# Will this change to a Trainium2 kernel pass its check?

The kernel runs 3 model parts in a row (ast, sdxl, stablelm) on the 8 cores of one Trainium2 chip. It is written with Tile and Bass and kept as a source tree under src/, which a build step joins into one file. The check builds it, runs it in the instruction-level simulator with the race detector on, and compares the outputs with a reference. The source before the change passes.

## The change

~~~diff
--- a/src/ast/attention.py
+++ b/src/ast/attention.py
@@ -27,7 +27,7 @@
     outs = [env.tile(f"a{i}.mu{u}") for u in range(3)]
     with Section(env, f"a{i}_attention") as s:
         banks = Banks(env)
-        s.warm(banks.flat(3), cfg.WARM)
+        s.warm(banks.flat(3), cfg.WARM[i])
         made, columns = {}, [slice(j * PART, (j + 1) * PART) for j in range(3)]
         jobs = [Job(weight, columns[j], bank, lambda token, j=j: made.update({j: token})) for j, bank in enumerate((4, 6, 2))]
         products.run(s, banks, source.group, jobs, source.rounds(), begun=env.stream.signal)
--- a/src/ast/config.py
+++ b/src/ast/config.py
@@ -4,7 +4,7 @@
 COLS = WIDTH // PART
 WHOLE = 1
 HIDDEN = 3072 // CORES // PART
-WARM, WARM_UP, WARM_OUT, WARM_NORM, WARM_SUM = 18, 24, 6, 10, 8
+WARM, WARM_UP, WARM_OUT, WARM_NORM, WARM_SUM = (12, 0), 13, 6, 8, 8
 GATHER_WAVES = 3
 EPS = "eps5"
 PAIR, ALL = ("core_a", "core_b"), ("core_a", "core_b", "hbm")
--- a/src/sdxl/config.py
+++ b/src/sdxl/config.py
@@ -6,7 +6,7 @@
 WHOLE = 2
 MINE = (WHOLE + 1) * HEAD
 HIDDEN = 5120 // CORES // PART
-WARM, WARM_UP, WARM_OUT, WARM_NORM, WARM_SUM = 18, 24, 6, 10, 8
+WARM, WARM_UP, WARM_OUT, WARM_NORM, WARM_SUM = 15, 15, 6, 8, 8
 GATHER_WAVES = 5
 EPS = "eps5"
 PAIR, ALL = ("core_a", "core_b"), ("core_a", "core_b", "hbm")
--- a/src/stablelm/attention.py
+++ b/src/stablelm/attention.py
@@ -20,8 +20,8 @@
         banks = Banks(env)
         s.warm(banks.flat(0), cfg.WARM)
         work = Projection(s, banks, cols, Gathered(env, "l", cfg.COLS, cfg.GATHER_WAVES))
-        work.products()
         heads = Heads(s, banks, work.ready, outs)
+        work.run([lambda i=i: heads.scores(i) for i in range(cfg.HEADS)])
         heads.run()
 def send(env):
     env.exchange.gather([(env.tile(f"l.mall{j}")[:], env.tile(f"l.m{j}")[:]) for j in range(BLOCKS)])
--- a/src/stablelm/causal.py
+++ b/src/stablelm/causal.py
@@ -19,15 +19,18 @@
         out = self.banks.flat(bank)[:size, : at + size]
         q, k = self.env.tile("q")[:, i, at : at + size], self.env.tile("k")[:, i, : at + size]
         made = self.masked(out, q, k, at, 0, (self.ready["q", i], self.ready["k", i], *self.banks.needs(bank)))
-        neg = self.work("neg", i)[:size, b : b + 1]
+        neg = self.least_of(i, b)[:size]
         self.least[i] = s.do("dve", self.env.nc.vector.tensor_reduce, out=neg, in_=out, axis=AXIS.X, op=ALU.max, negate=True, needs=(made,))
         self.banks.release(bank, 1, self.least[i])
+    def least_of(self, i, b):
+        column = i % 2 * len(ROWS) + b
+        return self.env.tile(f"neg{i // 2}")[:, column : column + 1]
     def turn(self, i):
         s, bank = self.s, 6 + i % 2
         row, needs = self.banks.flat(bank)[:1, :N], (self.least[i], *self.banks.needs(bank))
         for b, (at, size) in enumerate(ROWS):
-            turned = s.matmul(row[:, at : at + size], self.work("neg", i)[:size, b : b + 1], self.ident[:size, :size], needs=needs, mark=b == len(ROWS) - 1)
-        self.row[i] = s.do("act", self.env.nc.scalar.copy, self.env.tile("q")[HEAD : HEAD + 1, i, :N], row, needs=(turned,))
+            turned = s.matmul(row[:, at : at + size], self.least_of(i, b)[:size], self.ident[:size, :size], needs=needs, mark=b == len(ROWS) - 1)
+        self.row[i] = s.do("dve", self.env.nc.vector.tensor_copy, self.env.tile("q")[HEAD : HEAD + 1, i, :N], row, needs=(turned,))
         self.banks.release(bank, 1, self.row[i])
     def place(self, i, b):
         first = 2 + i % 2 * 2
@@ -57,24 +60,20 @@
         inverse = s.do("act", nc.scalar.activation, rinv, rinv, ACT.Exp, scale=-1.0, needs=(log,))
         self.mixed[i] = s.do("dve", nc.vector.tensor_tensor, out=self.outs[i], in0=sums[:HEAD, :N], in1=rinv, op=ALU.mult, needs=(inverse,))
         self.banks.release(6 + i % 2, 1, self.mixed[i], inverse)
-    def ahead(self, i, *blocks):
-        if i < len(self.outs):
-            for b in blocks:
-                self.score(i, b)
-    def follow(self, i):
-        self.ahead(i + 1, 0)
-        self.turn(i)
-        self.ahead(i + 1, 1)
+    def scores(self, i):
+        for b in range(len(ROWS)):
+            self.score(i, b)
     def run(self):
-        self.ahead(0, 0, 1, 2)
-        self.follow(0)
-        for i in range(len(self.outs)):
+        n = len(self.outs)
+        self.turn(0)
+        self.turn(1)
+        for i in range(n):
             self.weigh(i)
+            if i + 2 < n:
+                self.turn(i + 2)
             if i:
+                self.sum(i - 1)
                 self.divide(i - 1)
-            self.ahead(i + 1, 2)
-            self.sum(i)
-            if i + 1 < len(self.outs):
-                self.follow(i + 1)
-        self.divide(len(self.outs) - 1)
+        self.sum(n - 1)
+        self.divide(n - 1)
 
--- a/src/stablelm/project.py
+++ b/src/stablelm/project.py
@@ -10,42 +10,54 @@
     def __init__(self, s, banks, cols, source):
         self.s, self.env, self.banks, self.cols, self.source = s, s.env, banks, cols, source
         self.ready = {}
-    def products(self):
-        weight, depth = self.env.tile("l.wqkv"), cfg.COLS
-        for part in (range(depth // 2), range(depth // 2, depth)):
-            for bank, (kind, j) in enumerate(ORDER):
-                at = "kqv".index(kind) * cfg.MINE + j * PART
-                pairs = [(weight[:, k, at : at + PART], self.source.tokens(k, slice(0, SPAN))) for k in part]
-                end = part.stop == depth
-                made = self.s.accumulate(self.banks.flat(bank)[:, :WIDE], pairs, (), part.start == 0, end, end)
-                if end:
-                    self.last = made
-                    (self.values if kind == "v" else self.rotate)(kind, j, bank, made)
+    def run(self, scores):
+        *most, final = self.source.rounds()
+        for part in most:
+            for bank in range(len(ORDER)):
+                self.product(bank, part, part is most[0], False)
+        later = {4: [scores[0]], 5: [scores[1]], 6: scores[2:]}
+        for bank, (kind, j) in enumerate(ORDER):
+            made = self.product(bank, final, False, True)
+            follow = self.values(j, bank, made) if kind == "v" else self.rotate(kind, j, bank, made)
+            later.setdefault(bank + 1, []).insert(0, follow)
+            for call in later.get(bank, ()):
+                call()
+        for call in later[len(ORDER)]:
+            call()
+    def product(self, bank, part, begin, end):
+        kind, j = ORDER[bank]
+        at, weight = "kqv".index(kind) * cfg.MINE + j * PART, self.env.tile("l.wqkv")
+        pairs = [(weight[:, k, at : at + PART], self.source.tokens(k, slice(0, SPAN))) for k in part]
+        return self.s.accumulate(self.banks.flat(bank)[:, :WIDE], pairs, (), begin, end, end)
     def rotate(self, kind, j, bank, made):
         s, env, nc, n = self.s, self.env, self.env.nc, cfg.TOKENS
         flat, straight, crossed = (env.tile(f"l.{name}{bank}") for name in ("flat", "straight", "crossed"))
         bias, scale = (self.cols.col("b_k", j), 1.0) if kind == "k" else (env.tile("l.qbias")[:, j : j + 1], SCALE)
         out = s.do("act", nc.scalar.activation, flat[:], self.banks.flat(bank)[:, :n], ACT.Identity, bias=bias, scale=scale, needs=(made,))
         self.banks.release(bank, 1, out)
-        other = 6 + bank % 2
-        swapped = s.matmul(self.banks.flat(other)[:, :n], env.tile("l.rotate")[:], flat[:], needs=(out, *self.banks.needs(other)), mark=True)
-        cross = s.do("dve", nc.vector.tensor_tensor, out=crossed[:], in0=self.banks.flat(other)[:, :n], in1=env.tile("l.sin")[:], op=ALU.mult, needs=(swapped,))
-        self.banks.release(other, 1, cross)
         along = s.do("pool", nc.gpsimd.tensor_tensor, out=straight[:], in0=flat[:], in1=env.tile("l.cos")[:], op=ALU.mult, needs=(out,))
-        for i, (engine, queue) in enumerate((("dve", nc.vector), ("pool", nc.gpsimd))):
-            rows, slot = slice(i * HEAD, (i + 1) * HEAD), 2 * j + i
-            token = s.do(engine, queue.tensor_tensor, out=env.tile(kind)[:HEAD, slot, :n], in0=straight[rows, :], in1=crossed[rows, :], op=ALU.add, needs=(along, cross))
-            self.ready[kind, slot] = token
-    def values(self, kind, j, bank, made):
+        def follow():
+            other = 6 + bank % 2
+            swapped = s.matmul(self.banks.flat(other)[:, :n], env.tile("l.rotate")[:], flat[:], needs=(out, *self.banks.needs(other)), mark=True)
+            cross = s.do("dve", nc.vector.tensor_tensor, out=crossed[:], in0=self.banks.flat(other)[:, :n], in1=env.tile("l.sin")[:], op=ALU.mult, needs=(swapped,))
+            self.banks.release(other, 1, cross)
+            for i, (engine, queue) in enumerate((("dve", nc.vector), ("pool", nc.gpsimd))):
+                rows, slot = slice(i * HEAD, (i + 1) * HEAD), 2 * j + i
+                token = s.do(engine, queue.tensor_tensor, out=env.tile(kind)[:HEAD, slot, :n], in0=straight[rows, :], in1=crossed[rows, :], op=ALU.add, needs=(along, cross))
+                self.ready[kind, slot] = token
+        return follow
+    def values(self, j, bank, made):
         s, env, nc, n = self.s, self.env, self.env.nc, cfg.TOKENS
         vt, out = env.tile(f"vt{j}")[:, :n], self.banks.flat(bank)[:, : len(ROWS) * PART].rearrange("p (b c) -> p b c", c=PART)
         flat = s.do("act", nc.scalar.activation, vt, self.banks.flat(bank)[:, :n], ACT.Identity, bias=self.cols.col("b_v", j), needs=(made,))
-        for b, (at, size) in enumerate(ROWS):
-            turned = s.matmul(out[:size, b, :], vt[:, at : at + size], env.tile("ident")[:], needs=(flat,), mark=b == len(ROWS) - 1)
-        whole = cfg.TOKENS // PART
-        for size, part in ((PART, slice(0, whole)), (cfg.TOKENS % PART, slice(whole, whole + 1))):
-            dst = env.tile("v")[:size, part, 2 * j : 2 * j + 2, :HEAD]
-            token = s.do("act", nc.scalar.copy, dst, out[:size, part, :].rearrange("p b (n e) -> p b n e", e=HEAD), needs=(turned,))
-        self.ready["v", j] = token
-        self.banks.release(bank, 1, token)
+        def follow():
+            for b, (at, size) in enumerate(ROWS):
+                turned = s.matmul(out[:size, b, :], vt[:, at : at + size], env.tile("ident")[:], needs=(flat,), mark=b == len(ROWS) - 1)
+            whole = cfg.TOKENS // PART
+            for size, part in ((PART, slice(0, whole)), (cfg.TOKENS % PART, slice(whole, whole + 1))):
+                dst = env.tile("v")[:size, part, 2 * j : 2 * j + 2, :HEAD]
+                token = s.do("act", nc.scalar.copy, dst, out[:size, part, :].rearrange("p b (n e) -> p b n e", e=HEAD), needs=(turned,))
+            self.ready["v", j] = token
+            self.banks.release(bank, 1, token)
+        return follow
 
~~~

## Review

The diff rewrites the head loop of src/stablelm/causal.py and moves scores into the projection, so the neg tiles and the tokens kept in least and row are made in another order. Which banks do score, place, weigh, sum and divide use, and what does each wait for?

~~~text
$ cat -n src/stablelm/causal.py | sed -n '1,80p'
1	from src.common.shapes import ACT, ALU, AXIS, HEAD, PART
2	from src.stablelm import config as cfg
3	from src.stablelm.plan import ROWS
4	N = cfg.TOKENS
5	LATE = 256
6	class Heads:
7	    def __init__(self, s, banks, ready, outs):
8	        self.s, self.env, self.banks, self.ready, self.outs = s, s.env, banks, ready, outs
9	        self.mask, self.ident = s.env.tile("l.mask"), s.env.tile("ident")
10	        self.least, self.row, self.weighed, self.summed, self.mixed = {}, {}, {}, {}, {}
11	    def work(self, name, i):
12	        return self.env.tile(f"{name}{i % 2}")
13	    def masked(self, out, lhs, rhs, at, kind, needs):
14	        size = out.shape[0]
15	        self.s.matmul(out, lhs, rhs, True, False, needs)
16	        return self.s.matmul(out[:, at : at + size], self.ident[:size, :size], self.mask[:size, kind, :size], False, True, mark=True)
17	    def score(self, i, b):
18	        s, (at, size), bank = self.s, ROWS[b], b % 2
19	        out = self.banks.flat(bank)[:size, : at + size]
20	        q, k = self.env.tile("q")[:, i, at : at + size], self.env.tile("k")[:, i, : at + size]
21	        made = self.masked(out, q, k, at, 0, (self.ready["q", i], self.ready["k", i], *self.banks.needs(bank)))
22	        neg = self.work("neg", i)[:size, b : b + 1]
23	        self.least[i] = s.do("dve", self.env.nc.vector.tensor_reduce, out=neg, in_=out, axis=AXIS.X, op=ALU.max, negate=True, needs=(made,))
24	        self.banks.release(bank, 1, self.least[i])
25	    def turn(self, i):
26	        s, bank = self.s, 6 + i % 2
27	        row, needs = self.banks.flat(bank)[:1, :N], (self.least[i], *self.banks.needs(bank))
28	        for b, (at, size) in enumerate(ROWS):
29	            turned = s.matmul(row[:, at : at + size], self.work("neg", i)[:size, b : b + 1], self.ident[:size, :size], needs=needs, mark=b == len(ROWS) - 1)
30	        self.row[i] = s.do("act", self.env.nc.scalar.copy, self.env.tile("q")[HEAD : HEAD + 1, i, :N], row, needs=(turned,))
31	        self.banks.release(bank, 1, self.row[i])
32	    def place(self, i, b):
33	        first = 2 + i % 2 * 2
34	        return (first, 0) if b == 0 else (first + 1, (b - 1) * LATE)
35	    def weigh(self, i):
36	        s, weights, outs, made = self.s, self.work("weights", i), [], []
37	        for b, (at, size) in enumerate(ROWS):
38	            bank, column = self.place(i, b)
39	            outs.append(self.banks.flat(bank)[:size, column : column + N - at])
40	            needs = (self.row[i], *(self.banks.needs(bank) if column == 0 else ()))
41	            made.append(self.masked(outs[b], self.env.tile("k")[:, i, at : at + size], self.env.tile("q")[:, i, at:N], 0, 1, needs))
42	        for b, (at, size) in enumerate(ROWS):
43	            needs = (made[0] if b == 0 else made[-1], self.summed.get(i - 2))
44	            token = s.do("act", self.env.nc.scalar.activation, weights[:size, b, at:N], outs[b], ACT.Exp, needs=needs)
45	            self.weighed[i, b] = token
46	        for b in range(len(ROWS)):
47	            self.banks.release(self.place(i, b)[0], 1, token)
48	    def sum(self, i):
49	        s, weights, bank = self.s, self.work("weights", i), 6 + i % 2
50	        for b, (at, size) in enumerate(ROWS):
51	            needs = (self.weighed[i, b], self.ready["v", i // 2], *(self.banks.needs(bank) if b == 0 else ()))
52	            last = b == len(ROWS) - 1
53	            self.summed[i] = s.matmul(self.banks.flat(bank)[:, at:N], self.env.tile("v")[:size, b, i, :], weights[:size, b, at:N], b == 0, last, needs, last)
54	    def divide(self, i):
55	        s, nc, rinv, sums = self.s, self.env.nc, self.work("rinv", i)[:, :N], self.banks.flat(6 + i % 2)
56	        log = s.do("act", nc.scalar.activation, rinv, sums[HEAD:, :N], ACT.Ln, needs=(self.summed[i], self.mixed.get(i - 2)))
57	        inverse = s.do("act", nc.scalar.activation, rinv, rinv, ACT.Exp, scale=-1.0, needs=(log,))
58	        self.mixed[i] = s.do("dve", nc.vector.tensor_tensor, out=self.outs[i], in0=sums[:HEAD, :N], in1=rinv, op=ALU.mult, needs=(inverse,))
59	        self.banks.release(6 + i % 2, 1, self.mixed[i], inverse)
60	    def ahead(self, i, *blocks):
61	        if i < len(self.outs):
62	            for b in blocks:
63	                self.score(i, b)
64	    def follow(self, i):
65	        self.ahead(i + 1, 0)
66	        self.turn(i)
67	        self.ahead(i + 1, 1)
68	    def run(self):
69	        self.ahead(0, 0, 1, 2)
70	        self.follow(0)
71	        for i in range(len(self.outs)):
72	            self.weigh(i)
73	            if i:
74	                self.divide(i - 1)
75	            self.ahead(i + 1, 2)
76	            self.sum(i)
77	            if i + 1 < len(self.outs):
78	                self.follow(i + 1)
79	        self.divide(len(self.outs) - 1)
~~~

score uses banks 0 and 1, masked writes the bank its caller hands it (0 and 1 from score, 2 to 5 from weigh), turn, sum and divide use banks 6 and 7, and weigh uses place, banks 2 to 5. The diff's least_of needs tiles neg0 upward with a column up to i % 2 * len(ROWS) + b. How are neg, ROWS, ORDER, HEADS and WARM set in src/stablelm, and who else names them?

~~~text
$ grep -rnE 'neg|ROWS\b|ORDER|HEADS|WARM|SPAN|WIDE\b|rounds|MINE|COLS|GATHER_WAVES|TOKENS =' src/stablelm
src/stablelm/config.py:3:COLS = WIDTH // PART
src/stablelm/config.py:4:TOKENS = 320
src/stablelm/config.py:6:HEADS = 32 // CORES
src/stablelm/config.py:7:MINE = HEADS * HEAD
src/stablelm/config.py:9:WARM = 16
src/stablelm/config.py:10:GATHER_WAVES = 4
src/stablelm/causal.py:3:from src.stablelm.plan import ROWS
src/stablelm/causal.py:18:        s, (at, size), bank = self.s, ROWS[b], b % 2
src/stablelm/causal.py:22:        neg = self.work("neg", i)[:size, b : b + 1]
src/stablelm/causal.py:23:        self.least[i] = s.do("dve", self.env.nc.vector.tensor_reduce, out=neg, in_=out, axis=AXIS.X, op=ALU.max, negate=True, needs=(made,))
src/stablelm/causal.py:28:        for b, (at, size) in enumerate(ROWS):
src/stablelm/causal.py:29:            turned = s.matmul(row[:, at : at + size], self.work("neg", i)[:size, b : b + 1], self.ident[:size, :size], needs=needs, mark=b == len(ROWS) - 1)
src/stablelm/causal.py:37:        for b, (at, size) in enumerate(ROWS):
src/stablelm/causal.py:42:        for b, (at, size) in enumerate(ROWS):
src/stablelm/causal.py:46:        for b in range(len(ROWS)):
src/stablelm/causal.py:50:        for b, (at, size) in enumerate(ROWS):
src/stablelm/causal.py:52:            last = b == len(ROWS) - 1
src/stablelm/project.py:4:from src.stablelm.plan import ROWS
src/stablelm/project.py:5:SPAN = -(-cfg.TOKENS // cfg.SENT)
src/stablelm/project.py:6:WIDE = SPAN * cfg.SENT
src/stablelm/project.py:7:BLOCKS = cfg.MINE // PART
src/stablelm/project.py:8:ORDER = (("k", 0), ("q", 0), ("k", 1), ("q", 1), ("v", 0), ("v", 1))
src/stablelm/project.py:14:        weight, depth = self.env.tile("l.wqkv"), cfg.COLS
src/stablelm/project.py:16:            for bank, (kind, j) in enumerate(ORDER):
src/stablelm/project.py:17:                at = "kqv".index(kind) * cfg.MINE + j * PART
src/stablelm/project.py:18:                pairs = [(weight[:, k, at : at + PART], self.source.tokens(k, slice(0, SPAN))) for k in part]
src/stablelm/project.py:20:                made = self.s.accumulate(self.banks.flat(bank)[:, :WIDE], pairs, (), part.start == 0, end, end)
src/stablelm/project.py:41:        vt, out = env.tile(f"vt{j}")[:, :n], self.banks.flat(bank)[:, : len(ROWS) * PART].rearrange("p (b c) -> p b c", c=PART)
src/stablelm/project.py:43:        for b, (at, size) in enumerate(ROWS):
src/stablelm/project.py:44:            turned = s.matmul(out[:size, b, :], vt[:, at : at + size], env.tile("ident")[:], needs=(flat,), mark=b == len(ROWS) - 1)
src/stablelm/plan.py:5:COLUMNS = 2 * cfg.COLS + 6
src/stablelm/plan.py:6:ROWS = blocks(cfg.TOKENS, PART)
src/stablelm/plan.py:7:MEETINGS = [(b, r, at - cfg.SENT * r) for b, (at, size) in enumerate(ROWS) for r in range(CORES) if -size < at - cfg.SENT * r < cfg.SENT]
src/stablelm/plan.py:12:        Buffer("l.angles", [PART, 2, len(ROWS), cfg.TURNED // 2], BF16, "l.vectors", "l.tables"),
src/stablelm/plan.py:29:        *gathered.buffers("l", cfg.COLS, cfg.GATHER_WAVES, cfg.SENT, "s.sum", "l.qkv", "s.down"),
src/stablelm/plan.py:30:        Buffer("l.wqkv", [PART, cfg.COLS, 3 * cfg.MINE], BF16, "s.up", "l.qkv"),
src/stablelm/plan.py:31:        Buffer("l.wo", [PART, cfg.COLS, cfg.MINE], BF16, "s.up", "l.out"),
src/stablelm/plan.py:35:        *(Buffer(f"l.m{i}", [PART, cfg.TOKENS], BF16, "l.qkv", "l.out") for i in range(cfg.MINE // PART)),
src/stablelm/plan.py:36:        *(Buffer(f"l.mall{i}", [PART, CORES, cfg.TOKENS], BF16, "l.attn", "l.out") for i in range(cfg.MINE // PART)),
src/stablelm/plan.py:37:        *(Buffer(f"l.y{b}", [PART, cfg.MINE], BF16, "l.out", "l.end") for b, _ in enumerate(ROWS)),
(56 lines in all)
~~~

config.py:6 gives 4 heads, so the changed least_of asks for neg0 and neg1; ORDER is printed at project.py:8; the list was cut at 40 of 56 lines, and none of the printed lines sets the neg tiles. From plan.py:6: how are neg, q, k, l.flat, l.straight, l.crossed and vt placed, with which widths and phases?

~~~text
$ cat -n src/stablelm/plan.py | sed -n '1,75p'
1	from src.common import columns, gathered
2	from src.common.arena import Buffer
3	from src.common.shapes import BF16, CORES, F32, PART, SHARD, blocks
4	from src.stablelm import config as cfg
5	COLUMNS = 2 * cfg.COLS + 6
6	ROWS = blocks(cfg.TOKENS, PART)
7	MEETINGS = [(b, r, at - cfg.SENT * r) for b, (at, size) in enumerate(ROWS) for r in range(CORES) if -size < at - cfg.SENT * r < cfg.SENT]
8	EARLIEST = -min(start for _, _, start in MEETINGS)
9	WINDOW = EARLIEST + max(start for _, _, start in MEETINGS)
10	def tables():
11	    return [
12	        Buffer("l.angles", [PART, 2, len(ROWS), cfg.TURNED // 2], BF16, "l.vectors", "l.tables"),
13	        Buffer("l.turned", [cfg.TURNED // 2, 2, cfg.TOKENS], BF16, "l.tables", "l.tables"),
14	        Buffer("l.raw", [PART, 2 * PART + 2], F32, "l.vectors", "l.tables"),
15	        Buffer("l.masks", [PART, 2, PART], F32, "l.vectors", "l.tables"),
16	        Buffer("l.pick", [cfg.TURNED // 2, PART], BF16, "l.tables", "l.tables"),
17	        Buffer("l.rotate", [PART, PART], BF16, "l.tables", "l.qkv"),
18	        Buffer("l.mask", [PART, 2, PART], BF16, "l.tables", "l.qkv"),
19	        Buffer("l.odd.raw", [SHARD, WINDOW + PART], F32, "l.vectors", "l.tables"),
20	        Buffer("l.odd", [SHARD, WINDOW + PART], BF16, "l.tables", "l.out"),
21	        Buffer("l.cos", [PART, cfg.TOKENS], F32, "l.tables", "l.qkv"),
22	        Buffer("l.sin", [PART, cfg.TOKENS], F32, "l.tables", "l.qkv"),
23	    ]
24	def buffers():
25	    return [
26	        *columns.buffers("l", COLUMNS, "l.vectors", "l.vectors", "l.qkv"),
27	        *tables(),
28	        Buffer("l.n", [SHARD, cfg.WIDTH], BF16, "s.sum", "l.norm"),
29	        *gathered.buffers("l", cfg.COLS, cfg.GATHER_WAVES, cfg.SENT, "s.sum", "l.qkv", "s.down"),
30	        Buffer("l.wqkv", [PART, cfg.COLS, 3 * cfg.MINE], BF16, "s.up", "l.qkv"),
31	        Buffer("l.wo", [PART, cfg.COLS, cfg.MINE], BF16, "s.up", "l.out"),
32	        *(Buffer(f"l.flat{i}", [PART, cfg.TOKENS], BF16, "l.qkv", "l.qkv") for i in range(4)),
33	        *(Buffer(f"l.{n}{i}", [PART, cfg.TOKENS], F32, "l.qkv", "l.qkv") for i in range(4) for n in ("straight", "crossed")),
34	        Buffer("l.qbias", [PART, 2], F32, "l.tables", "l.qkv"),
35	        *(Buffer(f"l.m{i}", [PART, cfg.TOKENS], BF16, "l.qkv", "l.out") for i in range(cfg.MINE // PART)),
36	        *(Buffer(f"l.mall{i}", [PART, CORES, cfg.TOKENS], BF16, "l.attn", "l.out") for i in range(cfg.MINE // PART)),
37	        *(Buffer(f"l.y{b}", [PART, cfg.MINE], BF16, "l.out", "l.end") for b, _ in enumerate(ROWS)),
38	        *(Buffer(f"l.yall{b}", [PART, CORES, cfg.MINE], BF16, "l.out", "l.end") for b, _ in enumerate(ROWS)),
39	    ]
~~~

plan.py:32-33 gives a flat, straight and crossed tile to each of projections 0 to 3, all in phase l.qkv, but neg, q, k and vt are not set in those lines. From the names in least_of and score: where in src/ are neg, q, k, v, vt, weights and rinv set, who else uses cfg.WARM, and where is rounds defined?

~~~text
$ grep -rnE 'neg\b|"neg|vt|rinv|cfg\.WARM\b|def rounds|def units|rounds\(|"weights|neg\{|"q"|"ident"' src
src/sdxl/cross.py:32:    q, neg, per = env.tile("s.cq"), env.tile("s.cneg"), 512 // cfg.MEM
src/sdxl/cross.py:39:        negated_max(env, neg[:, first : first + len(some)], scores[:SHARD, : len(some), :], AXIS.X)
src/sdxl/cross.py:44:            env.nc.tensor.matmul(row[:1, m // PER, at : at + SHARD], lhsT=neg[:, o * PAIRS + m : o * PAIRS + m + 1], rhs=env.tile("ident")[:SHARD, :SHARD], start=True, stop=True)
src/sdxl/cross.py:55:    nc, weights, rinv, mixed = env.nc, env.tile("s.cp"), env.tile("s.crinv"), env.tile("s.cmix")
src/sdxl/cross.py:62:        inverse = rinv[:, first : first + 2 * PER].rearrange("p (i j) -> p i j", i=2)[:, :, :, None]
src/sdxl/cross.py:71:            nc.tensor.transpose(turned[:, j, :], flat[:, at : at + PART], env.tile("ident")[:SHARD, :SHARD])
src/sdxl/config.py:14:    **{f"sdxl_w_{n}": (None, PAIR) for n in ("q", "k", "v", "ck", "cv")},
src/sdxl/plan.py:27:        Buffer("s.cneg", [SHARD, 2 * pairs], BF16, "s.cross", "s.cross"),
src/sdxl/plan.py:29:        Buffer("s.crinv", [SHARD, 2 * pairs], F32, "s.cross", "s.cross"),
src/sdxl/memory.py:11:            nc.tensor.transpose(turned[:, j, :], raw[:, (first + j) * PART : (first + j + 1) * PART], env.tile("ident")[:])
src/sdxl/attention.py:22:        s.warm(banks.flat(3), cfg.WARM)
src/sdxl/attention.py:26:        products.run(s, banks, source.group, [job(0, 4), job(1, 6), job(2, 2)], source.rounds(), begun=env.stream.signal)
src/sdxl/attention.py:37:        ready = qkv.value(s, banks, 6, HEAD, slice(2, 3), made[4], env.tile("vt1"), (7, 7))
src/sdxl/attention.py:38:        ready += qkv.value(s, banks, 4, PART, slice(0, 2), made[3], env.tile("vt0"), (7, 7))
src/sdxl/weights.py:16:    return two(env, tile, "k", 0, 256) + two(env, tile, "q", 128, 320) + two(env, tile, "v", 384, 512)
src/common/norm.py:28:        ident, places, tokens = self.env.tile("ident"), {}, [None, None]
src/common/units.py:12:            Buffer(f"weights{i}", [PART, BLOCKS, UNIT], BF16, first, last),
src/common/units.py:13:            Buffer(f"rinv{i}", [HEAD, UNIT], F32, first, last),
src/common/units.py:14:            Buffer(f"neg{i}", [PART, 8], BF16, first, last),
src/common/units.py:28:        q, k, out = self.env.tile("q")[:, u.unit, b * PART : (b + 1) * PART], self.env.tile("k")[:, u.slot, :], self.banks.view(bank, 2)[:, :, :half]
src/common/units.py:32:        least = self.work("neg", i)[:, b : b + 1]
src/common/units.py:37:        neg, row = self.work("neg", i), self.banks.flat(bank)[:1, :UNIT]
src/common/units.py:40:            turned = s.matmul(row[:, b * PART : (b + 1) * PART], neg[:, b : b + 1], env.tile("ident")[:], needs=needs, mark=b == CUTS - 1)
src/common/units.py:41:        self.row[i] = s.do("dve", env.nc.vector.tensor_copy, env.tile("q")[HEAD : HEAD + 1, self.units[i].unit, :], row, needs=(turned,))
src/common/units.py:48:            made = s.matmul(out[:, n, :], k[:, at : at + PART], self.env.tile("q")[:, u.unit, :], needs=(self.row[i], *self.banks.needs(bank, 2)), mark=n == 1)
src/common/units.py:49:        token = s.do("act", self.env.nc.scalar.activation, self.work("weights", i)[:, 2 * j : 2 * j + 2, :], out, ACT.Exp, needs=(made, self.summed.get(i - BUFS)))
src/common/units.py:54:        out, v, weights = self.banks.flat(bank)[:, :UNIT], self.env.tile("v"), self.work("weights", i)
src/common/units.py:60:        self.logs = self.s.do("act", self.env.nc.scalar.activation, self.work("rinv", i)[:], sums, ACT.Ln, needs=needs)
src/common/units.py:62:        rinv = self.work("rinv", i)[:]
src/common/units.py:63:        self.inverse = self.s.do("act", self.env.nc.scalar.activation, rinv, rinv, ACT.Exp, scale=-1.0, needs=(self.logs,))
src/common/units.py:66:        sums, inverse = (ap.rearrange(by_core, t=HALF) for ap in (self.banks.flat(bank)[:HEAD, :UNIT], self.work("rinv", i)[:]))
src/common/shares.py:46:                        pairs = [(tile[:, start : min(start + PART, tile.shape[1])], env.tile("ident")[:]) for start in starts]
src/common/mlp.py:26:        rounds = [range(depth)] if first else source.rounds()
src/common/consts.py:8:        Buffer("ident", [PART, PART], BF16, first, last),
src/common/consts.py:17:    raw, ident = env.tile("ident_raw"), env.tile("ident")
src/common/columns.py:22:        nc.tensor.transpose(turned[:], env.tile(f"{self.tag}.rows")[: self.count, :], env.tile("ident")[: self.count, : self.count])
src/common/gathered.py:25:    def rounds(self):
src/common/softmax.py:6:    env.nc.tensor.matmul(psum[:, at : at + size], lhsT=env.tile("ident")[:size, :size], rhs=mask, start=False, stop=True)
src/common/softmax.py:13:        env.nc.tensor.matmul(row[:1, at : at + size], lhsT=column, rhs=env.tile("ident")[:size, :size], start=True, stop=True)
src/common/softmax.py:18:def mix(env, out, rinv, blocks):
(77 lines in all)
~~~

units.py:14 makes each neg tile 8 columns wide in BF16, and the changed columns run to 1 * 3 + 2 = 5, so distinct heads stay in distinct columns; gathered.py:25 defines rounds. The list was cut before every cfg.WARM user appeared. Who takes cfg.WARM and its siblings in src/, and where are Section, warm and Banks defined?

~~~text
$ grep -rnE 'WARM|def warm|class Section|class Banks|units\.buffers|units\.units' src
src/main.py:29:        *units.buffers(FIRST, LAST),
src/sdxl/cross.py:81:    rows.project(env, "s_cross_out", env.tile("s.x")[:], terms[:half], terms[half:], env.tile("s.bco")[:], mlp.follow(env, cols), warm=(0, cfg.WARM_NORM))
src/sdxl/config.py:9:WARM, WARM_UP, WARM_OUT, WARM_NORM, WARM_SUM = 18, 24, 6, 10, 8
src/sdxl/mlp.py:21:        s.warm(banks.flat(0), cfg.WARM_UP)
src/sdxl/mlp.py:33:    Shares(env, "s", WAVES).add(env.tile("s.x")[:], env.tile("s.bdown")[:], follow, warm=(cfg.WARM_SUM, cfg.WARM_NORM))
src/sdxl/attention.py:22:        s.warm(banks.flat(3), cfg.WARM)
src/sdxl/attention.py:54:    rows.project(env, "s_out", env.tile("s.x")[:], early, late, env.tile("s.bo")[:], cross.follow(env, cols), warm=(cfg.WARM_OUT, cfg.WARM_NORM))
src/common/section.py:12:class Section:
src/common/section.py:67:    def warm(self, out, count, needs=()):
src/common/units.py:5:WARM = 4
src/common/units.py:76:        self.s.warm(self.banks.flat(5), WARM, self.banks.needs(5))
src/common/banks.py:4:class Banks:
src/ast/config.py:7:WARM, WARM_UP, WARM_OUT, WARM_NORM, WARM_SUM = 18, 24, 6, 10, 8
src/ast/mlp.py:22:        s.warm(banks.flat(0), cfg.WARM_UP)
src/ast/mlp.py:33:    Shares(env, f"a{i}", WAVES).add(env.tile("a.x")[:], env.tile("a.bdown")[:, i, :], follow, warm=(cfg.WARM_SUM, cfg.WARM_NORM))
src/ast/attention.py:30:        s.warm(banks.flat(3), cfg.WARM)
src/ast/attention.py:57:    rows.project(env, f"a{i}_out", env.tile("a.x")[:], early, late, env.tile("a.bo")[:, i, :], mlp.follow(env, i, cols), warm=(cfg.WARM_OUT, cfg.WARM_NORM))
src/stablelm/config.py:9:WARM = 16
src/stablelm/attention.py:21:        s.warm(banks.flat(0), cfg.WARM)
~~~

The grep showed that WARM of ast is taken once, at ast/attention.py:30, and that Section stands at section.py:12 with warm at line 67. For the tuple entry 0 and the new order: how does warm treat a count of 0, how are do, matmul, accumulate and needs turned into semaphore waits, and what does mark count?

~~~text
$ cat -n src/common/section.py | sed -n '1,80p'
1	ENGINES = ("pe", "act", "dve", "pool")
2	class Token:
3	    def __init__(self, engine, value):
4	        self.engine, self.value = engine, value
5	class Semaphores:
6	    def __init__(self, env, sets=2):
7	        self.sets = [{e: env.tc.alloc_semaphore(f"section{i}_{e}") for e in ENGINES} for i in range(sets)]
8	        self.turn = 0
9	    def take(self):
10	        self.turn += 1
11	        return self.sets[self.turn % len(self.sets)]
12	class Section:
13	    def __init__(self, env, name):
14	        self.env, self.name, self.sems = env, name, env.semaphores.take()
15	        nc = env.nc
16	        self.queues = {"pe": nc.tensor, "act": nc.scalar, "dve": nc.vector, "pool": nc.gpsimd}
17	        self.count, self.seen, self.tiles = dict.fromkeys(ENGINES, 0), {}, {}
18	        self.last = {e: {} for e in ENGINES}
19	        self.open = {e: set() for e in ENGINES}
20	    def __enter__(self):
21	        self.done = {}
22	        self.body = self.env.tc.tile_critical(name=self.name, done=self.done)
23	        self.body.__enter__()
24	        return self
25	    def __exit__(self, *error):
26	        assert error[0] or not any(self.open.values()), f"{self.name}: the last matmul does not count"
27	        for engine in ENGINES:
28	            for name, value in self.last[engine].items():
29	                self.done.setdefault((self.sems[engine], value), []).append(self.tiles[name][:])
30	            if self.count[engine]:
31	                self.done.setdefault((self.sems[engine], self.count[engine]), [])
32	        return self.body.__exit__(*error)
33	    def need(self, engine, *tokens):
34	        for token in tokens:
35	            if token is not None and self.seen.get((engine, token.engine), 0) < token.value:
36	                self.queues[engine].wait_ge(self.sems[token.engine], token.value)
37	                self.seen[engine, token.engine] = token.value
38	    def touch(self, engine, aps):
39	        for ap in aps:
40	            name = getattr(getattr(ap, "tensor", None), "name", None)
41	            if name in self.env.arena.by_tensor:
42	                self.tiles[name] = self.env.arena.by_tensor[name]
43	                self.open[engine].add(name)
44	    def mark(self, engine, instruction):
45	        instruction.then_inc(self.sems[engine], 1)
46	        self.count[engine] += 1
47	        for name in self.open[engine]:
48	            self.last[engine][name] = self.count[engine]
49	        self.open[engine].clear()
50	        return Token(engine, self.count[engine])
51	    def do(self, engine, call, *args, needs=(), **kwargs):
52	        if engine == "pool" and self.count[engine]:
53	            needs = (*needs, Token(engine, self.count[engine]))
54	        self.need(engine, *needs)
55	        self.touch(engine, (*args, *kwargs.values()))
56	        return self.mark(engine, call(*args, **kwargs))
57	    def matmul(self, out, lhs, rhs, start=True, stop=True, needs=(), mark=False):
58	        self.need("pe", *needs)
59	        self.touch("pe", (out, lhs, rhs))
60	        instruction = self.env.nc.tensor.matmul(out, lhsT=lhs, rhs=rhs, start=start, stop=stop)
61	        return self.mark("pe", instruction) if mark else None
62	    def accumulate(self, out, pairs, needs=(), start=True, stop=True, mark=True):
63	        last, token = len(pairs) - 1, None
64	        for i, (lhs, rhs) in enumerate(pairs):
65	            token = self.matmul(out, lhs, rhs, start and i == 0, stop and i == last, needs if i == 0 else (), mark and i == last)
66	        return token
67	    def warm(self, out, count, needs=()):
68	        zeros = self.env.tile("zeros")
69	        for i in range(count):
70	            self.matmul(out, zeros[:, : out.shape[0]], zeros[:, : out.shape[1]], needs=needs, mark=i == count - 1)
~~~

section.py:67-70 shows a warm of count 0 emits nothing and marks nothing; need at 33-37 waits until the semaphore of a token's engine is at least the token's count, and skips tokens that are None and counts that the waiting engine has already waited for. From gathered.py:25: what does rounds return for four waves, and does it cover each k once?

~~~text
$ cat -n src/common/gathered.py | sed -n '1,60p'
1	from src.common.arena import Buffer
2	from src.common.shapes import BF16, CORES, PART
3	GROUP = 4
4	def buffers(tag, cols, waves, sent, first, last, free):
5	    size = cols // waves
6	    return [
7	        b
8	        for i in range(waves)
9	        for b in (
10	            Buffer(f"{tag}.hs{i}", [PART, size, sent], BF16, first, last),
11	            Buffer(f"{tag}.h{i}", [PART, CORES, size, sent], BF16, free, last),
12	        )
13	    ]
14	class Gathered:
15	    def __init__(self, env, tag, cols, waves):
16	        self.env, self.size, self.waves = env, cols // waves, waves
17	        assert self.size * waves == cols
18	        self.sent = [env.tile(f"{tag}.hs{i}") for i in range(waves)]
19	        self.every = [env.tile(f"{tag}.h{i}") for i in range(waves)]
20	    def mine(self, k):
21	        return self.sent[k // self.size][:, k % self.size, :]
22	    def send(self):
23	        flat = "p r k t -> p r (k t)", "p k t -> p (k t)"
24	        self.env.exchange.gather([(dst[:].rearrange(flat[0]), src[:].rearrange(flat[1])) for dst, src in zip(self.every, self.sent)])
25	    def rounds(self):
26	        return [range(at, at + self.size) for at in range(0, self.size * self.waves, self.size)]
27	    def tokens(self, k, cores, t=slice(None)):
28	        return self.every[k // self.size][:, cores, k % self.size, t]
29	    def group(self, k, i):
30	        return self.tokens(k, slice(i * GROUP, (i + 1) * GROUP))
~~~

Bank reuse in the new order rests on the tokens that Banks keeps, as causal.py:24, 31, 47 and 59 release and lines 21, 27, 40 and 51 ask for needs. The grep put Banks at banks.py:4. Does release replace or extend the tokens of a bank, and does needs clear them?

~~~text
$ cat -n src/common/banks.py | sed -n '1,40p'
1	from src.common.shapes import F32, PART
2	TILES = ((0, 2), (2, 2), (4, 2), (6, 2))
3	COLUMNS = 512
4	class Banks:
5	    def __init__(self, env):
6	        self.tiles = [(first, count, env.arena.banks(first, [PART, count, COLUMNS], F32)) for first, count in TILES]
7	        self.free = [()] * 8
8	    def view(self, bank, count=1):
9	        for first, n, tile in self.tiles:
10	            if first <= bank and bank + count <= first + n:
11	                return tile[:, bank - first : bank - first + count, :]
12	        raise AssertionError((bank, count))
13	    def flat(self, bank):
14	        return self.view(bank)[:, 0, :]
15	    def needs(self, bank, count=1):
16	        return [token for i in range(bank, bank + count) for token in self.free[i]]
17	    def release(self, bank, count, *tokens):
18	        for i in range(bank, bank + count):
19	            self.free[i] = tokens
~~~

gathered.py:25-26 yields contiguous ranges that cover each k once; banks.py:17-19 replaces a bank's tokens and needs keeps them. The open hazard is the counts of warm matmuls, 0 in one ast layer: who takes begun, signal and the warm argument, and does anything count on a warm instruction?

~~~text
$ grep -rnE 'begun|signal|warm|range\(.*(LAYERS|2)\)|for i in range\(2|tile_critical' src
src/sdxl/cross.py:45:        copy(q[HEAD : HEAD + 1, o].rearrange("p (i j) t -> p i (j t)", i=2), row[:1, :, : PER * SHARD])
src/sdxl/cross.py:53:        exponential(env, weights[:, o].rearrange("p (i j) t -> p i (j t)", i=2), scores[:, :, : PER * SHARD])
src/sdxl/cross.py:62:        inverse = rinv[:, first : first + 2 * PER].rearrange("p (i j) -> p i j", i=2)[:, :, :, None]
src/sdxl/cross.py:64:        dst = mixed[:, first : first + 2 * PER, :].rearrange("p (i j) e -> p i j e", i=2)
src/sdxl/cross.py:81:    rows.project(env, "s_cross_out", env.tile("s.x")[:], terms[:half], terms[half:], env.tile("s.bco")[:], mlp.follow(env, cols), warm=(0, cfg.WARM_NORM))
src/sdxl/mlp.py:21:        s.warm(banks.flat(0), cfg.WARM_UP)
src/sdxl/mlp.py:33:    Shares(env, "s", WAVES).add(env.tile("s.x")[:], env.tile("s.bdown")[:], follow, warm=(cfg.WARM_SUM, cfg.WARM_NORM))
src/sdxl/attention.py:22:        s.warm(banks.flat(3), cfg.WARM)
src/sdxl/attention.py:26:        products.run(s, banks, source.group, [job(0, 4), job(1, 6), job(2, 2)], source.rounds(), begun=env.stream.signal)
src/sdxl/attention.py:50:    middle = env.tile("s.ms")[:].rearrange("e (j h) t -> e j (h t)", h=2)
src/sdxl/attention.py:53:    late = [(middle[:, j, :], wos[:, j, :]) for j in range(CORES // 2)]
src/sdxl/attention.py:54:    rows.project(env, "s_out", env.tile("s.x")[:], early, late, env.tile("s.bo")[:], cross.follow(env, cols), warm=(cfg.WARM_OUT, cfg.WARM_NORM))
src/sdxl/weights.py:23:    by_pair = env.tile("s.wof")[:].rearrange("e (j o) c -> o e j c", o=2)
src/schedule.py:11:        before = env.stream.signals
src/schedule.py:16:                    env.stream.load(name.replace(".", "_"), make(), env.stream.signals if env.stream.signals > before else 0)
src/common/products.py:9:def run(s, banks, moving, jobs, rounds, ready=lambda k: (), beside=iter(()), begun=None):
src/common/products.py:19:                    if begun and last:
src/common/products.py:20:                        begun = begun()
src/common/section.py:22:        self.body = self.env.tc.tile_critical(name=self.name, done=self.done)
src/common/section.py:67:    def warm(self, out, count, needs=()):
src/common/units.py:76:        self.s.warm(self.banks.flat(5), WARM, self.banks.needs(5))
src/common/shares.py:32:    def add(self, x, bias, follow, warm):
src/common/shares.py:37:            s.warm(banks.flat(0), warm[0])
src/common/shares.py:53:            s.warm(banks.flat(7), warm[1])
src/common/stream.py:4:        self.env, self.turn, self.signals = env, 0, 0
src/common/stream.py:7:    def signal(self):
src/common/stream.py:9:        self.signals += 1
src/common/stream.py:14:        with self.env.tc.tile_critical(name="load_" + name, done={(arrived, 16 * len(loads)): [t[:] for t in tiles.values()]}):
src/common/mlp.py:27:        products.run(s, banks, source.group, jobs[first : first + len(PAIRS)], rounds, begun=None if first else s.env.stream.signal)
src/common/mlp.py:35:        dst = shares.part(c).rearrange("p (i s) t -> p i s t", i=2)
src/common/rows.py:4:def project(env, name, x, early, late, bias, follow, warm):
src/common/rows.py:10:        s.warm(banks.flat(0), warm[0])
src/common/rows.py:19:        s.warm(banks.flat(7), warm[1])
src/ast/layer.py:6:    return [(f"a{i}.{name}", lambda i=i, make=make: make(env, i)) for i in range(cfg.LAYERS) for name, make in parts]
src/ast/layer.py:16:    for i in range(cfg.LAYERS):
src/ast/mlp.py:22:        s.warm(banks.flat(0), cfg.WARM_UP)
src/ast/mlp.py:33:    Shares(env, f"a{i}", WAVES).add(env.tile("a.x")[:], env.tile("a.bdown")[:, i, :], follow, warm=(cfg.WARM_SUM, cfg.WARM_NORM))
src/ast/plan.py:39:        *(b for i in range(cfg.LAYERS) for b in layer(i)),
src/ast/attention.py:30:        s.warm(banks.flat(3), cfg.WARM)
src/ast/attention.py:33:        products.run(s, banks, source.group, jobs, source.rounds(), begun=env.stream.signal)
(50 lines in all)
~~~

The grep shows begun called inside products.run at products.py:19-20, with env.stream.signal, and warm counts also passed at rows.py:10 and 19 and shares.py:37 and 53. Does signal increment a semaphore on an instruction after the products, so that an omitted warm (count 0) moves nothing, and who waits on it?

~~~text
$ cat -n src/common/stream.py | sed -n '1,40p'
1	RING = 8
2	class Stream:
3	    def __init__(self, env):
4	        self.env, self.turn, self.signals = env, 0, 0
5	        self.ring = [env.tc.alloc_semaphore(f"stream{i}") for i in range(RING)]
6	        self.go = env.tc.alloc_semaphore("stream_go")
7	    def signal(self):
8	        self.env.nc.tensor.sem_inc(self.go, 1)
9	        self.signals += 1
10	    def load(self, name, loads, behind):
11	        queue, arrived = self.env.nc.sync, self.ring[self.turn % RING]
12	        self.turn += 1
13	        tiles = {view.tensor.name: self.env.arena.by_tensor[view.tensor.name] for view, _ in loads}
14	        with self.env.tc.tile_critical(name="load_" + name, done={(arrived, 16 * len(loads)): [t[:] for t in tiles.values()]}):
15	            if behind:
16	                queue.wait_ge(self.go, behind)
17	            for view, source in loads:
18	                queue.dma_start(out=view, in_=source).then_inc(arrived, 16)
~~~

stream.py:7-18 shows signal as a bare PE increment of stream_go, waited on by the sync queue in load; no warm matmul takes part. Still open: bank 3, which ast/attention.py:30 warms and a count of 0 leaves unwritten. Does products.run, called there with jobs on banks 4, 6 and 2, write bank 3 itself, and where does it call begun?

~~~text
$ cat -n src/common/products.py | sed -n '1,40p'
1	import itertools
2	from src.common.gathered import GROUP
3	from src.common.shapes import SHARD
4	PIECE = GROUP * SHARD
5	class Job:
6	    def __init__(self, weight, cols, bank, done):
7	        self.weight, self.cols, self.bank, self.done = weight, cols, bank, done
8	        self.rows = cols.stop - cols.start
9	def run(s, banks, moving, jobs, rounds, ready=lambda k: (), beside=iter(()), begun=None):
10	    for part in rounds:
11	        last = part is rounds[-1]
12	        for job in jobs:
13	            for i in (0, 1):
14	                out = banks.flat(job.bank + i)[: job.rows, :PIECE]
15	                for k in part:
16	                    begin, end = part is rounds[0] and k == part[0], last and k == part[-1]
17	                    needs = (*ready(k), *(banks.needs(job.bank + i) if begin else ()))
18	                    made = s.matmul(out, job.weight[:, k, job.cols], moving(k, i), begin, end, needs, end and i == 1)
19	                    if begun and last:
20	                        begun = begun()
21	                for other in itertools.islice(beside, 1):
22	                    other()
23	            if last:
24	                job.done(made)
25	def pair(banks, bank, rows):
26	    return banks.view(bank, 2)[rows, :, :PIECE]
27	def wide(ap):
28	    return ap.rearrange("p (i n) -> p i n", n=PIECE)
~~~

products.py:14-18 writes each job's own pair of banks with a start flag, bank 3 for the job on bank 2 included, and begun follows the first product of the last round. Still open: whether ast has just two layers for the two-entry WARM, how many outs stablelm passes, who still calls the removed products, ahead or follow, and where q and k are set.

~~~text
$ grep -rnE 'LAYERS.*=|\.products\(|\.ahead\(|self\.follow\(|outs = |Buffer\(f?"(q|k|v|vt[^"]*)"|memset|\.values\(|self\.rotate\)|work\.last|\.last\b' src
src/sdxl/memory.py:14:    nc.vector.memset(k[HEAD : HEAD + 1], 1.0)
src/sdxl/memory.py:15:    nc.vector.memset(v[:, :, HEAD:], 1.0)
src/sdxl/attention.py:19:    outs = [env.tile(f"s.mu{u}") for u in range(len(UNIT_SLOTS))]
src/sdxl/attention.py:35:        beside = iter([lambda b=b: work.ahead(0, b) for b in range(3)])
src/sdxl/attention.py:43:    outs = [env.tile(f"s.mu{u}") for u in range(len(UNIT_SLOTS))]
src/common/norm.py:14:        self.last = self.s.do("dve", self.env.nc.vector.bn_stats, out=self.slot(), in_=view, needs=needs)
src/common/norm.py:17:        self.last = self.s.do("dve", self.env.nc.vector.tensor_copy, self.slot(), src, needs=(self.last,))
src/common/norm.py:21:        both = s.do("dve", nc.vector.bn_aggr, out=self.work[: self.rows, MEAN : MEAN + 2], in_=stats, needs=(self.last,))
src/common/section.py:18:        self.last = {e: {} for e in ENGINES}
src/common/section.py:26:        assert error[0] or not any(self.open.values()), f"{self.name}: the last matmul does not count"
src/common/section.py:28:            for name, value in self.last[engine].items():
src/common/section.py:48:            self.last[engine][name] = self.count[engine]
src/common/section.py:55:        self.touch(engine, (*args, *kwargs.values()))
src/common/units.py:78:        self.ahead(1, 0, 1)
src/common/units.py:81:            self.ahead(i + 1, 2)
src/common/units.py:89:            self.ahead(i + 2, 0)
src/common/units.py:95:            self.ahead(i + 2, 1)
src/common/arena.py:6:        self.first, self.last = first, last
src/common/arena.py:14:    spans = {b.name: (number[b.first], number[b.last]) for b in buffers}
src/common/stream.py:14:        with self.env.tc.tile_critical(name="load_" + name, done={(arrived, 16 * len(loads)): [t[:] for t in tiles.values()]}):
src/common/rows.py:9:        outs = [banks.flat(i)[:SHARD, :size] for i, (_, size) in enumerate(cuts)]
src/common/consts.py:21:    nc.vector.memset(env.tile("ones")[:], 1.0)
src/common/consts.py:22:    nc.vector.memset(env.tile("zeros")[:], 0.0)
src/common/consts.py:24:        nc.vector.memset(env.tile(name)[:], value)
src/common/env.py:5:        self.tc, self.nc, self.ins, self.outs = tc, tc.nc, ins, outs
src/common/heads.py:12:        Buffer("q", [PART, UNITS, UNIT], BF16, first, last),
src/common/heads.py:13:        Buffer("k", [PART, SLOTS, TOKENS], BF16, first, last),
src/common/heads.py:14:        Buffer("v", [PART, TOKENS // PART, SLOTS, PART], BF16, first, last),
src/common/heads.py:15:        *(Buffer(f"vt{i}", [PART, TOKENS], BF16, first, last) for i in (0, 1)),
src/common/heads.py:18:    memset = env.nc.vector.memset
src/common/heads.py:19:    memset(env.tile("k")[HEAD:], 0.0)
src/common/heads.py:20:    memset(env.tile("k")[HEAD : HEAD + 1], 1.0)
src/common/heads.py:21:    memset(env.tile("v")[:, :, :, HEAD:], 1.0)
src/common/heads.py:22:    memset(env.tile("q")[HEAD:], 0.0)
src/common/heads.py:24:    env.nc.vector.memset(env.tile("q")[HEAD : HEAD + 1], 0.0)
src/ast/config.py:2:LAYERS = 2
src/ast/attention.py:27:    outs = [env.tile(f"a{i}.mu{u}") for u in range(3)]
src/ast/attention.py:40:        work.ahead(0, 0)
src/ast/attention.py:41:        ready = qkv.value(s, banks, 2, PART, slice(0, 2), made[2], env.tile("vt0"), (6, 7), cols.col("b_v", i), lambda: work.ahead(0, 1))
src/ast/attention.py:42:        work.ahead(0, 2)
(54 lines in all)
~~~

ast/config.py:2 shows 2 layers, matching the two WARM entries; heads.py:12-24 sets q and k, with row HEAD of q at 0 and row HEAD of k at 1. That list was cut at 40 of 54 lines, so the length of outs in stablelm stays unshown; causal.py:65-78 and the diff of stablelm/attention.py show callers of the removed methods, and whether there are others stays open; 4 outs is likely from config.py:6. Does the check confirm that the replaced waits are enough?

## Verdict

1. The change takes stablelm's scores into the projection, delays the follow parts of rotate and values until after the next bank's product (for the last bank, until after the loop's last product), starts turns two heads early, moves the row copy to dve and alters warm counts.
2. neg: the negated row maxima of heads 0 and 1 now live together in neg0. units.py:14 gives 8 columns; the highest used is 1*3+2=5. Closed.
3. Banks 0 and 1: score 0 follows product 4 and waits for the act reads of banks 0 and 1; each later block waits for the last reduction of its bank (causal.py:21-24; banks.py:16-19). Its q and k tokens come from the follows of banks 0 and 1. Closed.
4. Banks 6 and 7: for bank 6 the order is cross 2, turn 0, turn 2, sum 0, divide 0, sum 2. Each writer asks for the last release (causal.py:27, 51, 59). Bank 7 runs likewise. Closed.
5. Row HEAD of q: the dve write waits for turn on pe, which follows that head's scores; weigh waits for row[i]. Closed.
6. weights: exp of head 2 waits for summed[0], emitted one iteration earlier; rinv waits for mixed[i-2]. Closed.
7. Warm: count 0 emits nothing (section.py:67-70); products.py:14-18 starts its own banks; signal does not depend on warm. Closed.
8. The heaviest risk, the wait chain of step 4, has no cycle in the emitted order. Open: length of outs, likely 4.

Forecast: passes.

## The check

~~~text
tile_stack_ast_sdxl_stablelm.py: 46 modules, 1774 lines
Relative error of output 0 in the simulator: 3.862e-03
Relative error of output 1 in the simulator: 4.693e-03
Relative error of output 2 in the simulator: 4.713e-03
1 passed
~~~

## What the pass rests on

The check passed, with relative errors of 3.862e-03, 4.693e-03 and 4.713e-03, so the replaced waits are enough. Bank 6 now takes turn(2) between turn(0) and sum(0), and turn's release with row[i] is what makes sum wait. Where in lib/concourse does the simulator's race detector declare RaceCondition?

~~~text
$ grep -rnE 'RaceCondition|race_detect|vector clock|happens.before' lib/concourse
(library or docs, not printed)
~~~

The break depends on what each reader and writer of banks 6 and 7 waits for in the kernel as it passed. From banks.release in causal.py's turn: which lines of the changed causal.py release or ask for tokens, and is turn's release line unique in the file?

~~~text
$ grep -rnE 'release|needs\(|self\.row\[|self\.turn\(|self\.sum\(|self\.weigh\(' src/stablelm/causal.py
21:        made = self.masked(out, q, k, at, 0, (self.ready["q", i], self.ready["k", i], *self.banks.needs(bank)))
24:        self.banks.release(bank, 1, self.least[i])
30:        row, needs = self.banks.flat(bank)[:1, :N], (self.least[i], *self.banks.needs(bank))
33:        self.row[i] = s.do("dve", self.env.nc.vector.tensor_copy, self.env.tile("q")[HEAD : HEAD + 1, i, :N], row, needs=(turned,))
34:        self.banks.release(bank, 1, self.row[i])
43:            needs = (self.row[i], *(self.banks.needs(bank) if column == 0 else ()))
50:            self.banks.release(self.place(i, b)[0], 1, token)
54:            needs = (self.weighed[i, b], self.ready["v", i // 2], *(self.banks.needs(bank) if b == 0 else ()))
62:        self.banks.release(6 + i % 2, 1, self.mixed[i], inverse)
68:        self.turn(0)
69:        self.turn(1)
71:            self.weigh(i)
73:                self.turn(i + 2)
75:                self.sum(i - 1)
77:        self.sum(n - 1)
~~~

Among those lines of lib/, race_detector.pyi declares RaceCondition at line 41 and PsumBankConflict at 44. Turn's release at causal.py:34 occurs once, and sum asks for that bank at line 54. From the stub: what does the detector call unordered, and what raises the PSUM bank conflict instead?

~~~text
$ cat -n lib/concourse/race_detector.pyi | sed -n '1,75p'
(library or docs, not printed)
~~~

The stub mentions an engine's clock, and race_detector.pyi:44-49 describes PsumBankConflict as unordered accesses by two engines to the same PSUM bank inside the same quadrant of 32 partitions, reads included and overlap of bytes not required (a second case is that of two matmuls from different row tiles that write the bank); the printed lines do not show how the clocks are compared. Without line 34, sum(0) would ask only for older tokens of bank 6. Does the detector then report the dve read of turn(2) against sum(0)?

The release in turn (causal.py:34) hands row[i] to the next writer of its bank. In the new order turn(2) fills bank 6, dve copies that row to q, and sum(0) overwrites the bank before weigh(2) waits for row[2]. Without the release, needs in sum (line 54) returns the older token of the bank, which pe has already met. The waits of weigh(1) and turn(3) reach row[1] and least[3] at most. The pe write and the dve read of bank 6 are then unordered: a data race.

~~~diff
--- a/src/stablelm/causal.py
+++ b/src/stablelm/causal.py
@@ -31,7 +31,6 @@
         for b, (at, size) in enumerate(ROWS):
             turned = s.matmul(row[:, at : at + size], self.least_of(i, b)[:size], self.ident[:size, :size], needs=needs, mark=b == len(ROWS) - 1)
         self.row[i] = s.do("dve", self.env.nc.vector.tensor_copy, self.env.tile("q")[HEAD : HEAD + 1, i, :N], row, needs=(turned,))
-        self.banks.release(bank, 1, self.row[i])
     def place(self, i, b):
         first = 2 + i % 2 * 2
         return (first, 0) if b == 0 else (first + 1, (b - 1) * LATE)
~~~

Data race: the race detector should stop the run with RaceCondition or its PsumBankConflict, likely naming a tensor-engine matmul of sum (line 55 or near) and the vector copy of turn at line 33 in PSUM bank 6.

~~~text
tile_stack_ast_sdxl_stablelm.py: 46 modules, 1773 lines
E   concourse.bass_interp.WorkerRaceCondition: Worker process crashed during simulation: 1 (exit code 1), 2 (exit code 1), 3 (exit code 1), 4 (exit code 1), 5 (exit code 1), 6 (exit code 1), 7 (exit code 1), 8 (exit code 1)
E   Worker 1 raised bass_rust.PsumBankConflict: PSUM bank conflict (core 0): PE WRITE(bank6_3625) and the earlier DVE READ(bank6_3625) both use PSUM bank 6, partitions 0-31, and nothing orders them: the earlier instruction is DVE instruction #276 and engine PE is only synchronized with DVE instructions through #275. Two engines may not access one 2048-byte PSUM bank within the same 32-partition quadrant at the same time, reads included and whether or not their bytes overlap (here partitions 0-0 on DVE and 0-127 on PE): the bank is one single-ported RAM per partition and the hardware does not arbitrate. On trn2 the NEFF runs to completion and NRT reports TRAINIUM_NC_ERROR_TYPE_PSUM_COLLISION (NRT_EXEC_COMPLETED_WITH_ERR, code 1004), a colliding read can return corrupted data and a colliding Activation or DVE write is mostly dropped; measured for every pairing of a PE write, an Activation read or write and a DVE read or write in one block, clean across quadrants and across banks. Order the two with a semaphore wait, or put them on different banks. (neuron-cc's scheduler fences such pai
E   Prior Instruction I-3913 : DVE TensorCopy wait:S[section1_pe]>=114 out=[dt.bfloat16@q_112_set+123648:[[1920, 1], [1, 320]]] in=[dt.float32@bank6_3625_set:[[1024, 1], [1, 320]]]  update:S[section1_dve]++1 layer=timed_kernel/l.qkv
E   Current Instruction I-3934 :  PE Matmult wait:S[section1_act]>=57 out=[dt.float32@bank6_3625_set:[[1024, 128], [1, 320]]] in=[dt.bfloat16@weights0_362_set:[[2304, 128], [1, 320]], dt.bfloat16@v_110_set:[[3072, 128], [1, 128]]] start_tensor_calc=True stop_tensor_calc=False tile_size=(128, 128) tile_position=(0, 0)  layer=timed_kernel/l.qkv
E   Prior READ AP: PhysicalAccessPattern(ap=[[1024, 1], [1, 320]], offset=0, dtype=dt.float32, dynamic_ap_info=None, memref='bank6_3625', memsetref='bank6_3625_set', shape_register=None, bass_ap=None)
E   Current WRITE AP: PhysicalAccessPattern(ap=[[1024, 128], [1, 320]], offset=0, dtype=dt.float32, dynamic_ap_info=None, memref='bank6_3625', memsetref='bank6_3625_set', shape_register=None, bass_ap=None)
E   Prior Instruction Traceback:
E     File "test_sim_stack_ast_sdxl_stablelm.py", line 1161, in test_tile_stack_ast_sdxl_stablelm
E       _rtest()
E     File "test_sim_stack_ast_sdxl_stablelm.py", line 867, in test_tile_stack_ast_sdxl_stablelm
E       _ret = tile_stack_ast_sdxl_stablelm_kernel(tc, ins, outs)
E     File "src/main.py:48, in tile_stack_ast_sdxl_stablelm_kernel
E       schedule__run(env, work, [*ast_layer__loads(env), *sdxl_layer__loads(env), *stablelm_layer__loads(env)])
E     File "src/schedule.py:13, in schedule__run
E       work[stage]()
E     File "src/stablelm/layer.py:11, in <lambda>
E       "l.qkv": lambda: stablelm_attention__attend(env, cols),
E     File "src/stablelm/attention.py:25, in stablelm_attention__attend
E       heads.run()
E     File "src/stablelm/causal.py:72, in run
E       self.turn(i + 2)
E     File "src/stablelm/causal.py:33, in turn
E       self.row[i] = s.do("dve", self.env.nc.vector.tensor_copy, self.env.tile("q")[common_shapes__HEAD : common_shapes__HEAD + 1, i, :stablelm_causal__N], row, needs=(turned,))
E     File "src/common/section.py:56, in do
E       return self.mark(engine, call(*args, **kwargs))
E   Current Instruction Traceback:
E     File "test_sim_stack_ast_sdxl_stablelm.py", line 1161, in test_tile_stack_ast_sdxl_stablelm
E       _rtest()
E     File "test_sim_stack_ast_sdxl_stablelm.py", line 867, in test_tile_stack_ast_sdxl_stablelm
E       _ret = tile_stack_ast_sdxl_stablelm_kernel(tc, ins, outs)
E     File "src/main.py:48, in tile_stack_ast_sdxl_stablelm_kernel
E       schedule__run(env, work, [*ast_layer__loads(env), *sdxl_layer__loads(env), *stablelm_layer__loads(env)])
E     File "src/schedule.py:13, in schedule__run
E       work[stage]()
E     File "src/stablelm/layer.py:11, in <lambda>
E       "l.qkv": lambda: stablelm_attention__attend(env, cols),
E     File "src/stablelm/attention.py:25, in stablelm_attention__attend
E       heads.run()
E     File "src/stablelm/causal.py:74, in run
E       self.sum(i - 1)
...
E       self.summed[i] = s.matmul(self.banks.flat(bank)[:, at:stablelm_causal__N], self.env.tile("v")[:size, b, i, :], weights[:size, b, at:stablelm_causal__N], b == 0, last, needs, last)
E     File "src/common/section.py:60, in matmul
E       instruction = self.env.nc.tensor.matmul(out, lhsT=lhs, rhs=rhs, start=start, stop=stop)
E   (The other workers' errors are in this exception's `raised`, and on stderr.)
1 failed
~~~

## Why

In the changed src/stablelm/causal.py, turn(2) fills bank 6, the vector engine copies that row into q, and sum(0) writes the bank next. The release in turn leaves row[2] as the bank's token, and sum asks for it through banks.needs. The break deleted that release line, for every head; worker 1 raised PsumBankConflict for bank 6 between the copy, DVE instruction #276, and sum's matmul on PE, which was synchronized with DVE only through #275. That run bears out the wait of sum(0) on row[2]; neither run isolates the other waits or the warm counts.

Before the change and in the version that passed, turn leaves row[i] with Banks for the bank's next writer; in the new order the kernel held with that token and failed without it.

Read before the verdict: src/stablelm/causal.py:1-80, src/stablelm/plan.py:1-75, src/common/section.py:1-80, src/common/gathered.py:1-60, src/common/banks.py:1-40, src/common/stream.py:1-40, src/common/products.py:1-40.
